# Will this change to a Trainium2 kernel pass its check?

The kernel runs 3 model parts in a row (eva02, sana, gemma270) on the 8 cores of one Trainium2 chip. It is written with Tile and Bass and kept as a source tree under src/, which a build step joins into one file. The check builds it, runs it in the instruction-level simulator with the race detector on, and compares the outputs with a reference. The source before the change passes.

## The change

~~~diff
--- a/src/common/arena.py
+++ b/src/common/arena.py
@@ -2,13 +2,14 @@
 FP32, BF16 = mybir.dt.float32, mybir.dt.bfloat16
 WIDTH = {FP32: 4, BF16: 2}
 BASE, END = 16512, 228320
-SLOT_BYTES, SLOTS = 6912, 15
+MAIL_BYTES = 7104
+SLOT_BYTES, SLOTS = 6912, 16
 REGIONS = {
     "const": 16 * 1024,
     "ring": SLOT_BYTES * SLOTS,
     "early": 34816,
-    "mail": 14464,
-    "work": END - BASE - 16 * 1024 - SLOT_BYTES * SLOTS - 34816 - 14464,
+    "mail": MAIL_BYTES,
+    "work": END - BASE - 16 * 1024 - SLOT_BYTES * SLOTS - 34816 - MAIL_BYTES,
 }
 def region_start(name):
     at = BASE
--- a/src/eva02/attend.py
+++ b/src/eva02/attend.py
@@ -55,16 +55,18 @@
             inst = m.nc.vector.tensor_scalar(dst, ps, bias, None, OP.add)
         L.mixT_at.append(lane.mark(inst))
         m.bank_free(L.mixT_at[-1], half)
-def run(m, L, cols):
+def run(m, L, cols, after_rows):
+    L.rounds = 0
     for tile in range(8):
-        peaks.find(m, L, 0, tile, 2 * (tile % 3))
+        peaks.find(m, L, 0, tile, 2 * (tile % 3), by_act=tile % 2 == 1)
         if tile == 4:
             peaks.to_row(m, L, 0, 0, 6)
-    peaks.find(m, L, 1, 0, 2 * (8 % 3))
+    peaks.find(m, L, 1, 0, 4)
     peaks.to_row(m, L, 0, 1, 7)
-    peaks.find(m, L, 1, 1, 2 * (9 % 3))
+    after_rows()
     scores(m, L, 0)
     scores(m, L, 1)
+    peaks.find(m, L, 1, 1, 6)
     for step in range(16):
         values(m, L, step)
         if step < 6:
--- a/src/eva02/layer.py
+++ b/src/eva02/layer.py
@@ -10,7 +10,7 @@
     L.va_ones = pool.mark(g.memset(L.va, 1.0))
 def begin(m, L):
     L.rstd_at, L.z_at, L.turned, L.hT_at = {}, {}, {}, {0: [], 1: []}
-    L.raw_at, L.swapped, L.turns, L.arm_at, L.row_at, L.peak_at, L.mix_at = {}, {}, 0, {}, {}, {}, {}
+    L.raw_at, L.products_at, L.turn_free, L.turns, L.arm_at, L.row_at, L.peak_at, L.mix_at = {}, {}, [None, None], 0, {}, {}, {}, {}
     L.p_at, L.p_free = [None] * 3, [None] * 3
 def projections(m, L, cols):
     act, dve = m.act, m.dve
@@ -26,21 +26,22 @@
     qkv.project(m, L, "q", 0, cols)
     qkv.project(m, L, "k", 0, cols)
     norm_in.transposes(m, L, 1)
+    for n in "qk":
+        rope.products(m, L, n, 0)
     norm_in.leave(m, L, 1, cols, [act, dve, act, dve])
     qkv.project_v(m, L, 0)
+    for n in "qk":
+        rope.combine(m, L, n, 0)
+    qkv.project(m, L, "k", 1, cols)
     qkv.keep_v(m, L, 0)
-    for n in "qk":
-        rope.swap(m, L, n, 0)
-        rope.turn(m, L, n, 0)
-    qkv.project(m, L, "k", 1, cols)
+    rope.products(m, L, "k", 1)
     qkv.project(m, L, "q", 1, cols)
-    rope.swap(m, L, "k", 1)
+    rope.combine(m, L, "k", 1)
+    rope.products(m, L, "q", 1)
     qkv.project_v(m, L, 1)
     m.stream.done("e_qkv", L.v_done)
     L.early_free = [L.v_done]
-    rope.swap(m, L, "q", 1)
-    rope.turn(m, L, "k", 1)
-    rope.turn(m, L, "q", 1)
+    rope.combine(m, L, "q", 1)
     qkv.keep_v(m, L, 1)
 def rest(m, L, cols, rows, with_half):
     marks = project.project(m, L, rows)
--- a/src/eva02/peaks.py
+++ b/src/eva02/peaks.py
@@ -1,17 +1,27 @@
 from concourse import mybir
 OP = mybir.AluOpType
+LOWEST = -3.0e38
 ROW = (64, 0)
-def find(m, L, h, tile, pair):
+def find(m, L, h, tile, pair, by_act=False):
     q, k = L.arm["q"], L.arm["k"]
     for half in range(2):
         m.pe.wait(L.arm_at["q", tile // 4], L.arm_at["k", half])
         m.bank_wait(pair + half)
         rhs = k[:, h, half * 512 : half * 512 + 512]
         inst = m.nc.tensor.matmul(m.psum.bank(pair + half), q[:, h, tile * 128 : (tile + 1) * 128], rhs, start=True, stop=True)
-    m.dve.wait(m.pe.mark(inst))
-    both = m.psum.banks(pair, 2).rearrange("p a b -> p (a b)")
-    inst = m.nc.vector.tensor_reduce(L.peak[:, h, tile : tile + 1], both, mybir.AxisListType.X, OP.max)
-    mark = L.peak_at[h, tile] = m.dve.mark(inst)
+    done, both = m.pe.mark(inst), m.psum.banks(pair, 2).rearrange("p a b -> p (a b)")
+    peak = L.peak[:, h, tile : tile + 1]
+    if by_act:
+        slot = L.p[:, L.rounds % 3, :]
+        m.act.wait(done, L.p_free[L.rounds % 3])
+        mark = m.act.mark(m.nc.scalar.copy(slot, both))
+        m.dve.wait(mark)
+        inst = m.nc.vector.tensor_scalar(slot, slot, LOWEST, LOWEST, OP.max, OP.max, accum_out=peak)
+        L.p_free[L.rounds % 3] = L.peak_at[h, tile] = m.dve.mark(inst)
+        L.rounds += 1
+    else:
+        m.dve.wait(done)
+        mark = L.peak_at[h, tile] = m.dve.mark(m.nc.vector.tensor_reduce(peak, both, mybir.AxisListType.X, OP.max))
     m.bank_free(mark, pair, pair + 1)
 def to_row(m, L, h, half, bank):
     tiles = range(half * 4, half * 4 + 4)
--- a/src/eva02/qkv.py
+++ b/src/eva02/qkv.py
@@ -26,10 +26,10 @@
     L.v_done = m.pe.mark(inst)
 def keep_v(m, L, g):
     bank = BANKS["v", g]
-    m.dve.wait(L.v_done, L.va_ones)
+    m.act.wait(L.v_done, L.va_ones)
     src = m.psum.bank(bank).rearrange("p (t h e) -> p t h e", t=4, h=2)
     for h in range(2):
-        mark = m.dve.mark(m.nc.vector.tensor_copy(L.va[:, g * 4 : g * 4 + 4, h, 0:64], src[:, :, h, :]))
+        mark = m.act.mark(m.nc.scalar.copy(L.va[:, g * 4 : g * 4 + 4, h, 0:64], src[:, :, h, :]))
     m.bank_free(mark, bank)
     L.va_at = mark
 
--- a/src/eva02/rope.py
+++ b/src/eva02/rope.py
@@ -1,26 +1,26 @@
 from concourse import mybir
 from src.eva02.qkv import BANKS
 OP = mybir.AluOpType
-def swap(m, L, n, g):
-    bank = BANKS[n, g]
-    m.pe.wait(L.raw_at[n, g], m.const["eye_at"])
+def products(m, L, n, g):
+    x = L.raw[n][:, g * 512 : (g + 1) * 512]
+    v, dve = m.nc.vector, m.dve
+    dve.wait(L.raw_at[n, g], L.trig_ready, L.turn_free[L.turns % 2])
+    slot = L.turns % 2
+    at = slice(g * 512, (g + 1) * 512)
+    dve.mark(v.tensor_tensor(L.t1[:, slot, :], x, L.cosT[:, at], OP.mult))
+    L.products_at[n, g] = (slot, dve.mark(v.tensor_tensor(L.t2[:, slot, :], x, L.sinT[:, at], OP.mult)))
+    L.turns += 1
+def combine(m, L, n, g):
+    bank, at, t = BANKS[n, g], slice(g * 512, (g + 1) * 512), m.nc.tensor
+    slot, done = L.products_at[n, g]
+    m.pe.wait(done, m.const["eye_at"])
     m.bank_wait(bank)
-    x = L.raw[n][:, g * 512 : (g + 1) * 512]
-    L.swapped[n, g] = m.pe.mark(m.nc.tensor.matmul(m.psum.bank(bank), m.const["swap"], x, start=True, stop=True))
-def turn(m, L, n, g):
-    bank, at = BANKS[n, g], g * 512
-    x = L.raw[n][:, at : at + 512]
-    v, dve = m.nc.vector, m.dve
-    slot = L.turns % 2
-    dve.wait(L.raw_at[n, g], L.trig_ready)
-    a = dve.mark(v.tensor_tensor(L.t1[:, slot, :], x, L.cosT[:, at : at + 512], OP.mult))
-    dve.wait(L.swapped[n, g])
-    b = dve.mark(v.tensor_tensor(L.t2[:, slot, :], m.psum.bank(bank), L.sinT[:, at : at + 512], OP.mult))
-    m.bank_free(b, bank)
-    dve.wait(a, b, L.arm_filled)
-    for h in range(2):
-        rows = slice(h * 64, h * 64 + 64)
-        done = dve.mark(v.tensor_tensor(L.arm[n][rows, h, at : at + 512], L.t1[rows, slot, :], L.t2[rows, slot, :], OP.add))
-    L.turns += 1
-    L.arm_at[n, g] = done
+    t.matmul(m.psum.bank(bank), m.const["eye"], L.t1[:, slot, :], start=True, stop=False)
+    summed = L.turn_free[slot] = m.pe.mark(t.matmul(m.psum.bank(bank), m.const["swap"], L.t2[:, slot, :], start=False, stop=True))
+    m.act.wait(summed, L.arm_filled)
+    a = m.act.mark(m.nc.scalar.copy(L.arm[n][0:64, 0, at], m.psum.bank(bank)[0:64, :]))
+    m.dve.wait(summed, L.arm_filled)
+    b = m.dve.mark(m.nc.vector.tensor_copy(L.arm[n][64:128, 1, at], m.psum.bank(bank)[64:128, :]))
+    m.bank_free([a, b], bank)
+    L.arm_at[n, g] = [a, b]
 
--- a/src/gemma270/plan.py
+++ b/src/gemma270/plan.py
@@ -40,8 +40,8 @@
         self.fin = w.put("fin", [128, C.KT, C.TOKENS], FP32)
         self.out16 = w.put("out16", [128, C.KT, C.TOKENS], BF16)
         self.rows = w.put("rows", [128, C.D], BF16)
-        self.all = s.place("g_all", [128, 8, C.KT, 2], FP32, "mail", 11552)
-        self.parts = s.place("g_parts", [128, 8, C.KT * C.TOKENS], FP32, "mail", 11904)
+        self.all = s.place("g_all", [128, 8, C.KT, 2], FP32, "mail", 3904)
+        self.parts = s.place("g_parts", [128, 8, C.KT * C.TOKENS], FP32, "mail", 4256)
 def cols():
     n = lambda x: "gemma270_" + x
     return [(n("g_a"), 5), (n("g_a2"), 5), (n("g_m"), 5), (n("g_m2"), 5), (n("g_qn"), 2), (n("g_kn"), 2), (n("cos"), 1), (n("sin"), 1)]
--- a/src/schedule.py
+++ b/src/schedule.py
@@ -49,20 +49,18 @@
         tokens.tables(m, E)
         cols.turn(3)
         eva02.projections(m, E, cols)
-        rows.clear()
-        rows.load(m.pool, "e", EVA_ROWS)
-        scols.load(m.pool)
-        rows.load(m.pool, "s", SANA_ROWS)
-        gcols.load(m.pool)
-        attend.run(m, E, cols)
+        attend.run(m, E, cols, rows.clear)
         m.preload("Silu")
+        m.stream.issue(upto=m.stream.loads[15].name)
+        load_cache(m, G, E.early_free)
+        rows.load(m.sp, "all", EVA_ROWS + SANA_ROWS)
+        scols.load(m.sp)
+        gcols.load(m.sp)
         project.trade(m, E)
         scols.turn(3)
         gcols.turn(4)
         eva02.rest(m, E, cols, rows, lambda half, mark: norm_in.moments(m, S, half, mark))
-        m.stream.issue(upto="e_up5")
-        load_cache(m, G, E.early_free)
-        m.stream.issue(upto="s_o2")
+        m.stream.issue(upto="s_up0")
     with m.section("sana"):
         m.preload("Gelu_apprx_tanh")
         there = []
~~~

## Review

The diff cuts the mail region from 14464 to 7104 bytes and adds a sixteenth ring slot, yet moves placements of gemma270/plan.py alone. Which other placements in src/ name the mail region, at which offsets, and which lines use SLOTS or the stream's issue and done?

~~~text
$ grep -rnE '"mail"|SLOTS|SLOT_BYTES|stream\.(issue|done|loads)|"early"' src
src/sana/project.py:12:        m.stream.done(f"s_o{c}", done)
src/sana/plan.py:27:        self.shares = m.sbuf.place("s_shares", [128, 8, C.SHARE], FP32, "mail", 2048)
src/sana/plan.py:28:        self.state = m.sbuf.place("s_state", [128, 8 * C.SHARE], BF16, "mail", 2048 + 8 * C.SHARE * 4)
src/sana/ffn.py:13:        m.stream.done(f"s_up{c}", done)
src/sana/ffn.py:38:        m.stream.done(f"s_down{i}", marks[2])
src/sana/qkv.py:11:    m.stream.done(f"s_{n}{c}", done)
src/sana/qkv.py:42:        m.stream.done(f"s_q{c}", done)
src/schedule.py:63:        m.stream.issue(upto="e_up5")
src/schedule.py:65:        m.stream.issue(upto="s_o2")
src/schedule.py:74:        m.stream.issue()
src/common/arena.py:5:SLOT_BYTES, SLOTS = 6912, 15
src/common/arena.py:8:    "ring": SLOT_BYTES * SLOTS,
src/common/arena.py:9:    "early": 34816,
src/common/arena.py:10:    "mail": 14464,
src/common/arena.py:11:    "work": END - BASE - 16 * 1024 - SLOT_BYTES * SLOTS - 34816 - 14464,
src/common/stream.py:10:        ring = m.sbuf.place("ring", [128, arena.SLOTS, arena.SLOT_BYTES // 2], BF16, "ring", 0)
src/common/stream.py:11:        self.slots = [ring[:, i, :] for i in range(arena.SLOTS)]
src/common/stream.py:12:        self.sems = [m.tc.alloc_semaphore(f"slot{i}") for i in range(arena.SLOTS)]
src/common/stream.py:13:        self.level = [0] * arena.SLOTS
src/common/stream.py:18:            load.slot = i % arena.SLOTS
src/common/stream.py:41:            if i >= arena.SLOTS:
src/common/stream.py:42:                lane.wait(self.loads[i - arena.SLOTS].freed)
src/gemma270/plan.py:9:        self.k = s.place("g_k", [128, C.SEQS, C.TILES, 2, 128], BF16, "early", 0)
src/gemma270/plan.py:10:        self.v = s.place("g_v", [128, C.SEQS, C.TILES, 2, 128], BF16, "early", 17408)
src/gemma270/plan.py:43:        self.all = s.place("g_all", [128, 8, C.KT, 2], FP32, "mail", 11552)
src/gemma270/plan.py:44:        self.parts = s.place("g_parts", [128, 8, C.KT * C.TOKENS], FP32, "mail", 11904)
src/eva02/layer.py:39:    m.stream.done("e_qkv", L.v_done)
src/eva02/project.py:19:        m.stream.done(f"e_o{i}", marks[1])
src/eva02/plan.py:7:        self.x = place("e_x", [128, 8, C.D], BF16, "early", 0)
src/eva02/plan.py:8:        self.hT = place("e_hT", [128, C.KT, C.TOKENS], BF16, "early", 16384)
src/eva02/plan.py:28:        self.recv = place("e_recv", [128, 8, 128], BF16, "mail", 0)
src/eva02/ffn.py:20:            m.stream.done(f"e_{n}{c}", marks[n])
src/eva02/ffn.py:53:        m.stream.done(f"e_down{i}", marks[1])
~~~

Mail is also named by sana/plan.py lines 27 and 28 (s_shares at 2048, s_state behind it) and eva02/plan.py line 28 (e_recv at 0), neither touched by the diff. How large in terms of C.SHARE are s_shares and s_state in src/sana/plan.py, with g_all now beginning at 3904?

~~~text
$ cat -n src/sana/plan.py | sed -n '1,50p'
1	from src.common.arena import BF16, FP32, Shelf
2	from src.common.stream import Load
3	from src.sana import config as C
4	Y0_AT = 32768
5	class Plan:
6	    def __init__(self, m, y0):
7	        self.y0 = y0
8	        w = Shelf(m.sbuf, "s", "work")
9	        self.z = w.put("z", [128, C.D], BF16)
10	        self.hT = w.put("hT", [128, C.KT, 128], BF16)
11	        self.x1 = w.put("x1", [128, C.D], FP32)
12	        self.mix = w.put("mix", [128, C.D], BF16)
13	        self.mixT = w.put("mixT", [128, C.KT, 128], BF16)
14	        self.part = w.put("part", [128, 8 * C.SHARE], FP32)
15	        self.total = w.put("total", [128, C.SHARE], BF16)
16	        self.den = w.put("den", [128, 4, C.GROUPS], FP32)
17	        self.shelf = w
18	        mark = w.at + 1024
19	        w2 = Shelf(m.sbuf, "s", "work", mark)
20	        self.k = w2.put("k", [128, C.D], BF16)
21	        self.v = w2.put("v", [128, C.HEADS, C.WITH_SUM], BF16)
22	        self.qT = w2.put("qT", [128, C.KT, 128], BF16)
23	        assert w2.at <= Y0_AT, w2.at
24	        w3 = Shelf(m.sbuf, "s", "work", mark)
25	        self.hidT = w3.put("hidT", [128, C.HID_KT, 128], BF16)
26	        self.y = w3.put("y", [128, C.D], BF16)
27	        self.shares = m.sbuf.place("s_shares", [128, 8, C.SHARE], FP32, "mail", 2048)
28	        self.state = m.sbuf.place("s_state", [128, 8 * C.SHARE], BF16, "mail", 2048 + 8 * C.SHARE * 4)
29	def ktiles(w, a, b):
30	    return w[:, a:b].rearrange("(k p) n -> p k n", p=128)
31	def loads(ins):
32	    w = {k: ins["sana_w_" + k] for k in ("q", "k", "v", "o", "mup", "mdown")}
33	    out = []
34	    for n in "kvqo":
35	        for c in range(C.CHUNKS):
36	            out.append(Load(f"s_{n}{c}", [(0, [128, C.KT, C.CHUNK], ktiles(w[n], c * C.CHUNK, (c + 1) * C.CHUNK))]))
37	    for c, (a, b) in enumerate(C.UP):
38	        out.append(Load(f"s_up{c}", [(0, [128, C.KT, b - a], ktiles(w["mup"], a, b))]))
39	    for i in range(7):
40	        out.append(Load(f"s_down{i}", [(0, [128, 3, C.D], ktiles(w["mdown"][i * 384 : (i + 1) * 384, :], 0, C.D))]))
41	    tail = [(0, [128, C.D], w["mdown"][2688:2816, :]), (C.D, [C.LAST, C.D], w["mdown"][2816:2880, :])]
42	    out.append(Load("s_down7", tail))
43	    return out
~~~

Those lines leave the number SHARE open, since it comes from src/sana/config.py; s_shares takes 32 bytes and s_state 16 bytes per unit of it. The first grep put the ring, its semaphores and the wait on freed in src/common/stream.py. In which order are loads issued, on which queue, and does issue(upto=loads[15].name) wait on a slot or assume a prior done?

~~~text
$ cat -n src/common/stream.py | sed -n '1,62p'
1	from src.common import arena
2	from src.common.arena import BF16
3	class Load:
4	    def __init__(self, name, parts):
5	        self.name, self.parts = name, parts
6	        self.ready = self.freed = self.slot = None
7	class Stream:
8	    def __init__(self, m):
9	        self.m = m
10	        ring = m.sbuf.place("ring", [128, arena.SLOTS, arena.SLOT_BYTES // 2], BF16, "ring", 0)
11	        self.slots = [ring[:, i, :] for i in range(arena.SLOTS)]
12	        self.sems = [m.tc.alloc_semaphore(f"slot{i}") for i in range(arena.SLOTS)]
13	        self.level = [0] * arena.SLOTS
14	        self.loads, self.issued, self.by_name = [], 0, {}
15	    def plan(self, loads):
16	        for load in loads:
17	            i = len(self.loads)
18	            load.slot = i % arena.SLOTS
19	            self.level[load.slot] += 16 * len(load.parts)
20	            load.ready = (self.sems[load.slot], self.level[load.slot], None)
21	            self.loads.append(load)
22	            self.by_name[load.name] = load
23	    def view(self, load, part):
24	        at, shape, _ = load.parts[part]
25	        n = 1
26	        for d in shape[1:]:
27	            n *= d
28	        flat = self.slots[load.slot][0 : shape[0], at : at + n]
29	        return flat if len(shape) == 2 else flat.rearrange("p (a b) -> p a b", b=shape[2])
30	    def use(self, name, part=0):
31	        load = self.by_name[name]
32	        self.m.pe.wait(load.ready)
33	        return self.view(load, part)
34	    def done(self, name, mark):
35	        self.by_name[name].freed = mark
36	    def issue(self, upto=None, queue=None):
37	        lane = queue or self.m.sp
38	        while self.issued < len(self.loads):
39	            i = self.issued
40	            load = self.loads[i]
41	            if i >= arena.SLOTS:
42	                lane.wait(self.loads[i - arena.SLOTS].freed)
43	            for part, (_, _, source) in enumerate(load.parts):
44	                lane.e.dma_start(out=self.view(load, part), in_=source).then_inc(self.sems[load.slot], 16)
45	            self.issued += 1
46	            if load.name == upto:
47	                return
~~~

issue runs on m.sp unless a queue is given; from index 16 on it waits on the freed mark of the load sixteen places back, and the number 16 comes from SLOTS. Line 6 starts freed as None, and done (line 35) stores the mark. In src/schedule.py, in which order are the loads planned and issued, and what surrounds the hunk, including rows, scols and load_cache?

~~~text
$ cat -n src/schedule.py | sed -n '1,80p'
1	from src.common import consts, order
2	from src.common.arena import Shelf
3	from src.common.exchange import Exchange
4	from src.common.machine import Machine
5	from src.common.stream import Stream
6	from src.eva02 import attend, layer as eva02, project, tokens
7	from src.eva02.plan import Plan as EvaPlan, loads as eva_loads
8	from src.gemma270 import cache, layer as gemma, tables as gemma_tables
9	from src.gemma270.plan import Plan as GemmaPlan, cols as gemma_cols, load_cache, loads as gemma_loads
10	from src.sana import layer as sana, norm_in
11	from src.sana.plan import Plan as SanaPlan, loads as sana_loads
12	EVA_COLS = [("eva02_g_a", 8), ("eva02_b_a", 8), ("eva02_g_m", 8), ("eva02_b_m", 8), ("eva02_g_hid", 21), ("eva02_b_hid", 21), ("eva02_b_q", 1), ("eva02_b_k", 1), ("eva02_b_v", 1)]
13	SANA_COLS = [("sana_g_a", 9), ("sana_b_a", 9), ("sana_g_m", 9), ("sana_b_m", 9), ("sana_b_q", 9), ("sana_b_mup", 23)]
14	EVA_ROWS = [("eva02_b_gate", 0, 0, 0), ("eva02_b_up", 32, 0, 0), ("eva02_b_o", 96, 0, 0), ("eva02_b_down", 96, 0, 1024)]
15	SANA_ROWS = [("sana_b_k", 64, 0, 0), ("sana_b_v", 64, 0, 1152), ("sana_b_o", 0, 1, 0), ("sana_b_mdown", 32, 1, 0)]
16	def store(nc, out, sent, own):
17	    for rows, target in order.halves(own, order.blocks(out[:, :])[0]):
18	        nc.sync.dma_start(out=target, in_=rows)
19	    target = out[:, :].rearrange("(i s r) d -> i s r d", s=8, r=2)
20	    source = sent.rearrange("(s r i) d -> i s r d", s=8, r=2)
21	    nc.sync.dma_start(out=target[:, 1:8], in_=source[:, 1:8], cond=nc.sync.partition_id() == 0)
22	def program(tc, ins, outs):
23	    nc = tc.nc
24	    y0_all = nc.dram_tensor("y0_all", [1024, 1024], outs[0].dtype)[:, :]
25	    y1_all = nc.dram_tensor("y1_all", [1024, 1152], outs[0].dtype)[:, :]
26	    m = Machine(tc, ins)
27	    m.stream, m.exchange = Stream(m), Exchange(m)
28	    m.stream.plan(eva_loads(ins) + sana_loads(ins) + gemma_loads(ins))
29	    E = EvaPlan(m)
30	    S = SanaPlan(m, E.y)
31	    G = GemmaPlan(m, S.y)
32	    shelf = Shelf(m.sbuf, "c", "const")
33	    consts.place(m, shelf)
34	    cols = consts.Columns(m, shelf, "e", EVA_COLS)
35	    scols = consts.Columns(m, shelf, "s", SANA_COLS)
36	    gcols = consts.Columns(m, shelf, "g", gemma_cols())
37	    rows = consts.Rows(m, shelf, 2688, 2)
38	    with m.section("eva02"):
39	        consts.load(m, m.act)
40	        tokens.load_trig(m, E)
41	        tokens.load_all(m, E)
42	        consts.build(m)
43	        for x in (cols, scols, gcols):
44	            x.clear()
45	        cols.load(m.act)
46	        eva02.begin(m, E)
47	        eva02.fill(m, E)
48	        tokens.load_own(m, E)
49	        tokens.tables(m, E)
50	        cols.turn(3)
51	        eva02.projections(m, E, cols)
52	        rows.clear()
53	        rows.load(m.pool, "e", EVA_ROWS)
54	        scols.load(m.pool)
55	        rows.load(m.pool, "s", SANA_ROWS)
56	        gcols.load(m.pool)
57	        attend.run(m, E, cols)
58	        m.preload("Silu")
59	        project.trade(m, E)
60	        scols.turn(3)
61	        gcols.turn(4)
62	        eva02.rest(m, E, cols, rows, lambda half, mark: norm_in.moments(m, S, half, mark))
63	        m.stream.issue(upto="e_up5")
64	        load_cache(m, G, E.early_free)
65	        m.stream.issue(upto="s_o2")
66	    with m.section("sana"):
67	        m.preload("Gelu_apprx_tanh")
68	        there = []
69	        def while_state_travels():
70	            gemma_tables.build(m, G, gcols)
71	            for i in range(len(cache.GROUPS)):
72	                cache.turn_keys(m, G, i, 3 + i % 4, (m.act, m.dve)[i % 2])
73	        sana.run(m, S, scols, rows, lambda: there.append(m.exchange.to_first("y0", y0_all, E.y, E.y_at)), while_state_travels)
74	        m.stream.issue()
75	        m.exchange.await_at_first(there[0], y0_all)
76	    store(nc, outs[0], y0_all, E.y)
77	    with m.section("gemma270_attention"):
78	        m.preload("Exp")
79	        gemma.attention(m, G, S.y_at, lambda: there.append(m.exchange.to_first("y1", y1_all, S.y, [S.y_at])))
80	        m.exchange.await_at_first(there[1], y1_all)
~~~

The stream's lines left open what lane.wait does with an empty freed mark, or with a nested list of marks such as the diff's arm_at pair. The first grep shows the wait called on lanes, and the diff calls m.pe.wait with lists. How do wait, mark, bank_wait and bank_free in src/common/machine.py treat None and lists, and which engines do they order?

~~~text
$ cat -n src/common/machine.py | sed -n '1,80p'
1	from contextlib import contextmanager
2	from concourse import mybir
3	from src.common import arena
4	class Lane:
5	    def __init__(self, tc, engine, name):
6	        self.e = engine
7	        self.sem = tc.alloc_semaphore(f"{name}_count")
8	        self.n, self.seen, self.section = 0, {}, None
9	    def enter(self, section):
10	        self.n, self.section = 0, section
11	        self.seen = {k: v for k, v in self.seen.items() if k[1] is None}
12	    def mark(self, inst):
13	        inst.then_inc(self.sem, 1)
14	        self.n += 1
15	        return (self.sem, self.n, self.section)
16	    @property
17	    def so_far(self):
18	        return (self.sem, self.n, self.section)
19	    def wait(self, *marks):
20	        for m in marks:
21	            if isinstance(m, list):
22	                self.wait(*m)
23	            elif m is not None and m[2] in (None, self.section):
24	                sem, value, section = m
25	                key = (id(sem), section)
26	                if self.seen.get(key, 0) < value:
27	                    self.e.wait_ge(sem, value)
28	                    self.seen[key] = value
29	class Batch:
30	    def __init__(self, tc, name):
31	        self.sem = tc.alloc_semaphore(name)
32	        self.n = 0
33	    def add(self, lane, out, in_):
34	        lane.e.dma_start(out=out, in_=in_).then_inc(self.sem, 16)
35	        self.n += 16
36	    @property
37	    def all(self):
38	        return (self.sem, self.n, None)
39	class Machine:
40	    def __init__(self, tc, ins):
41	        nc = tc.nc
42	        self.tc, self.nc, self.ins = tc, nc, ins
43	        self.pe = Lane(tc, nc.tensor, "pe")
44	        self.act = Lane(tc, nc.scalar, "act")
45	        self.dve = Lane(tc, nc.vector, "dve")
46	        self.pool = Lane(tc, nc.gpsimd, "pool")
47	        self.sp = Lane(tc, nc.sync, "sp")
48	        self.lanes = (self.pe, self.act, self.dve, self.pool, self.sp)
49	        self.sbuf = arena.Sbuf(nc)
50	        self.psum = arena.Psum(nc)
51	        self.const = {}
52	        self.stream = None
53	        self.exchange = None
54	    @contextmanager
55	    def section(self, name):
56	        done = {}
57	        for lane in self.lanes:
58	            lane.enter(name)
59	        self.psum.free = [None] * 8
60	        before = {i.name for i in self.nc.all_instructions()}
61	        with self.tc.tile_critical(name=name, done=done):
62	            self.also = {}
63	            yield self
64	            body = [i for i in self.nc.all_instructions() if i.name not in before]
65	            mine = [*self.sbuf.touched(body), self.psum.t[:]]
66	            for lane in self.lanes[:4]:
67	                if lane.n:
68	                    done[(lane.sem, lane.n)] = mine
69	            for (sem, value, _), tensors in self.also.items():
70	                done[(sem, value)] = tensors
71	    def preload(self, function):
72	        self.nc.scalar.preload_act_table(getattr(mybir.ActivationFunctionType, function))
73	    def bank_wait(self, bank):
74	        self.pe.wait(self.psum.free[bank])
75	    def bank_free(self, mark, *banks):
76	        for b in banks:
77	            self.psum.free[b] = mark
~~~

Lane.wait skips None and unfolds lists (lines 19 to 24), so an unset freed mark means no wait. Hazards: ring reuse, row loads on SP, mail overlap, rope sign after swapping products, L.p shared by peaks and scores, banks 6 and 7, early overwritten by load_cache. In src/eva02/attend.py, which banks, L.p slots and peaks do scores and values use, and on which waits?

~~~text
$ cat -n src/eva02/attend.py | sed -n '1,80p'
1	from concourse import mybir
2	from src.eva02 import peaks
3	OP = mybir.AluOpType
4	ACT = mybir.ActivationFunctionType
5	SUM_BANKS = {0: (4, 5), 1: (6, 7)}
6	def scores(m, L, step):
7	    h, tile = divmod(step, 8)
8	    pair = 2 * (step % 2)
9	    for half in range(2):
10	        m.pe.wait(L.row_at[h, half])
11	        m.bank_wait(pair + half)
12	        lhs = L.arm["k"][:, h, tile * 128 : (tile + 1) * 128]
13	        inst = m.nc.tensor.matmul(m.psum.bank(pair + half), lhs, L.arm["q"][:, h, half * 512 : half * 512 + 512], start=True, stop=True)
14	    m.act.wait(m.pe.mark(inst), L.p_free[step % 3])
15	    src = m.psum.banks(pair, 2).rearrange("p a b -> p (a b)")
16	    mark = m.act.mark(m.nc.scalar.activation(L.p[:, step % 3, :], src, ACT.Exp, bias=m.const["zero"][:, 0:1], scale=0.125))
17	    m.bank_free(mark, pair, pair + 1)
18	    L.p_at[step % 3] = mark
19	def values(m, L, step):
20	    h, tile = divmod(step, 8)
21	    m.pe.wait(L.p_at[step % 3], L.va_at)
22	    for q in range(8):
23	        bank = SUM_BANKS[h][q // 4]
24	        first = tile == 0 and q % 4 == 0
25	        if first:
26	            m.bank_wait(bank)
27	        out = m.psum.bank(bank)[:, (q % 4) * 65 : (q % 4) * 65 + 65]
28	        lhs = L.p[:, step % 3, q * 128 : (q + 1) * 128]
29	        inst = m.nc.tensor.matmul(out, lhs, L.va[:, tile, h, 0:65], start=first, stop=tile == 7, skip_group_check=True)
30	    L.p_free[step % 3] = m.pe.mark(inst)
31	def divide(m, L, h):
32	    v, dve = m.nc.vector, m.dve
33	    dve.wait(L.p_free[(h * 8 + 7) % 3])
34	    for half in range(2):
35	        bank = SUM_BANKS[h][half]
36	        src = m.psum.bank(bank, 260).rearrange("p (q e) -> p q e", e=65)
37	        over = L.over[:, h, half * 4 : half * 4 + 4]
38	        dve.wait(dve.mark(v.reciprocal(over, src[:, :, 64])))
39	        dst = L.mix[:, half * 4 : half * 4 + 4, h * 64 : h * 64 + 64]
40	        L.mix_at[h, half] = dve.mark(v.tensor_tensor(dst, src[:, :, 0:64], over.unsqueeze(2).to_broadcast([128, 4, 64]), OP.mult))
41	        m.bank_free(L.mix_at[h, half], bank)
42	def turn_mix(m, L, cols):
43	    L.mixT_at = []
44	    for half, lane in ((0, m.act), (1, m.dve)):
45	        m.pe.wait(L.mix_at[0, half], L.mix_at[1, half])
46	        m.bank_wait(half)
47	        ps = m.psum.half_words(half, 512)
48	        for i in range(4):
49	            inst = m.nc.tensor.transpose(ps[:, i * 128 : (i + 1) * 128], L.mix[:, half * 4 + i, :], m.const["eye"])
50	        lane.wait(m.pe.mark(inst))
51	        dst, bias = L.mixT[:, half * 512 : half * 512 + 512], cols.col("eva02_b_v", 0)
52	        if lane is m.act:
53	            inst = m.nc.scalar.activation(dst, ps, ACT.Identity, bias=bias, scale=1.0)
54	        else:
55	            inst = m.nc.vector.tensor_scalar(dst, ps, bias, None, OP.add)
56	        L.mixT_at.append(lane.mark(inst))
57	        m.bank_free(L.mixT_at[-1], half)
58	def run(m, L, cols):
59	    for tile in range(8):
60	        peaks.find(m, L, 0, tile, 2 * (tile % 3))
61	        if tile == 4:
62	            peaks.to_row(m, L, 0, 0, 6)
63	    peaks.find(m, L, 1, 0, 2 * (8 % 3))
64	    peaks.to_row(m, L, 0, 1, 7)
65	    peaks.find(m, L, 1, 1, 2 * (9 % 3))
66	    scores(m, L, 0)
67	    scores(m, L, 1)
68	    for step in range(16):
69	        values(m, L, step)
70	        if step < 6:
71	            scores(m, L, step + 2)
72	            peaks.find(m, L, 1, step + 2, 6)
73	        elif step == 6:
74	            peaks.to_row(m, L, 1, 0, 6)
75	            peaks.to_row(m, L, 1, 1, 7)
76	            scores(m, L, 8)
77	        elif step == 7:
78	            scores(m, L, 9)
79	            divide(m, L, 0)
80	        elif step < 14:
~~~

Banks and L.p close on lines 10 to 18 and 30: score 0 waits p_free[0] that the last ACT round sets, and find on banks 6 and 7 waits bank_wait. Row loading is still open. How is the swap constant formed in src/common/consts.py, and where does Rows start?

~~~text
$ grep -rnE '.*' src/common/consts.py
1:import numpy as np
2:from concourse import mybir
3:from src.common.arena import BF16, FP32, Shelf
4:from src.common.machine import Batch
5:OP = mybir.AluOpType
6:def swap_matrix():
7:    p = np.zeros((128, 128), np.float32)
8:    for i in range(0, 128, 2):
9:        p[i + 1, i] = -1.0
10:        p[i, i + 1] = 1.0
11:    return p
12:def place(m, shelf):
13:    c = m.const
14:    c["raw"] = shelf.put("raw", [128, 256], FP32)
15:    c["eye32"] = c["raw"][:, 0:128]
16:    c["pair"] = shelf.put("pair", [128, 256], BF16)
17:    c["eye"], c["swap"] = c["pair"][:, 0:128], c["pair"][:, 128:256]
18:    for name, n, dtype in (("ones", 128, BF16), ("ones32", 128, FP32), ("zero", 8, FP32), ("minus_half", 16, FP32), ("spare", 8, FP32)):
19:        c[name] = shelf.put(name, [128, n], dtype)
20:    c["hot"] = shelf.put("hot", [128, 4, 128], BF16)
21:def load(m, lane):
22:    table = m.nc.inline_tensor(np.concatenate([np.eye(128, dtype=np.float32), swap_matrix()], axis=1), name="eye_swap")
23:    m.preload("Exp")
24:    batch = Batch(m.tc, "eye_load")
25:    batch.add(lane, m.const["raw"], table[:, :])
26:    m.const["eye32_at"] = batch.all
27:def build(m):
28:    nc, c = m.nc, m.const
29:    for name, value in (("ones", 1.0), ("ones32", 1.0), ("zero", 0.0), ("minus_half", -0.5)):
30:        c["ones_at"] = m.pool.mark(nc.gpsimd.memset(c[name], value))
31:    m.pool.wait(c["ones_at"])
32:    m.pool.mark(nc.gpsimd.tensor_tensor(c["spare"][:, 0:1], c["ones32"][:, 0:1], c["minus_half"][:, 0:1], OP.pow))
33:    hot = c["hot"]
34:    m.dve.wait(m.dve.mark(nc.vector.memset(hot, 0.0)))
35:    for i in range(4):
36:        c["hot_at"] = m.dve.mark(nc.vector.memset(hot[32 * i : 32 * i + 1, i, :], 1.0))
37:    m.dve.wait(c["eye32_at"])
38:    c["eye_at"] = m.dve.mark(nc.vector.tensor_copy(c["pair"], c["raw"]))
39:class Rows:
40:    def __init__(self, m, shelf, width, slots):
(95 lines in all)
~~~

The grep showed swap_matrix signed, -1 at [i+1, i] and +1 at [i, i+1] (lines 8 to 10), so swapping after the sine product keeps the result if both members of a pair share one sine; it stopped at line 40, just after Rows starts on line 39. Which engine and marks stand in Rows and Columns, and does Rows.load accept an extra name and the SP queue?

~~~text
$ cat -n src/common/consts.py | sed -n '39,95p'
39	class Rows:
40	    def __init__(self, m, shelf, width, slots):
41	        self.m, self.width = m, width
42	        self.t = shelf.put("rows", [128, slots, width], BF16)
43	        self.at, self.batch = {}, {}
44	    def clear(self):
45	        self.zeroed = self.m.pool.mark(self.m.nc.gpsimd.memset(self.t, 0.0))
46	    def load(self, lane, group, names):
47	        batch = self.batch.setdefault(group, Batch(self.m.tc, f"rows_{group}"))
48	        lane.wait(self.zeroed)
49	        for name, part, slot, col in names:
50	            source = self.m.ins[name]
51	            n = source.shape[0]
52	            batch.add(lane, self.t[part : part + 1, slot, col : col + n], source[:].unsqueeze(0))
53	            self.at[name] = (part, slot, col, group)
54	    def row(self, name, a, b):
55	        part, slot, col, group = self.at[name]
56	        self.m.pe.wait(*(x.all for x in self.batch.values()), self.m.const["hot_at"])
57	        return self.m.const["hot"][:, part // 32, :], self.t[:, slot, col + a : col + b]
58	class Columns:
59	    def __init__(self, m, shelf, group, names):
60	        self.m, self.at, self.group = m, {}, group
61	        total = 0
62	        for name, n in names:
63	            self.at[name] = (total, n)
64	            total += n
65	        self.total = total
66	        self.raw = shelf.put(f"stage_{group}", [128, 128], BF16)
67	        self.t = shelf.put(f"cols_{group}", [128, total], FP32)
68	    def clear(self):
69	        self.zeroed = self.m.pool.mark(self.m.nc.gpsimd.memset(self.raw, 0.0))
70	    def load(self, lane):
71	        batch = Batch(self.m.tc, f"cols_{self.group}")
72	        lane.wait(self.zeroed)
73	        for name, (at, n) in self.at.items():
74	            source = self.m.ins[name]
75	            if len(source.shape) == 2:
76	                source = source[0, :]
77	            whole = source.shape[0] // 128
78	            batch.add(lane, self.raw[at : at + whole, :], source[0 : whole * 128].rearrange("(n p) -> n p", p=128))
79	            if whole < n:
80	                rest = source[whole * 128 :]
81	                batch.add(lane, self.raw[at + whole : at + n, 0 : rest.shape[0]], rest.unsqueeze(0))
82	        self.loaded = batch.all
83	    def turn(self, bank):
84	        m = self.m
85	        m.pe.wait(self.loaded, m.const["eye_at"])
86	        m.bank_wait(bank)
87	        out = m.psum.half_words(bank, self.total)
88	        done = m.pe.mark(m.nc.tensor.transpose(out, self.raw[0 : self.total, :], m.const["eye"][0 : self.total, 0 : self.total]))
89	        m.act.wait(done)
90	        self.ready = m.act.mark(m.nc.scalar.copy(self.t, out))
91	        m.bank_free(self.ready, bank)
92	    def col(self, name, i):
93	        at, n = self.at[name]
94	        assert i < n
95	        return self.t[:, at + i : at + i + 1]
~~~

Rows.row waits for the batch totals of each group (line 56), and Rows.load waits the pool memset (line 48), so row loads on SP keep their guard. The size of s_shares and s_state is still open. What do src/sana/config.py and other lines give for SHARE, and who writes and reads shares and state?

~~~text
$ grep -rnE 'SHARE|GROUPS *=|WITH_SUM *=|HEADS *=|\.shares|S\.state|L\.state|\.parts\b|G\.all|L\.all\b|^ *(KT|TOKENS|D)\b.*=|def place|assert|sinT|t1 =|t2 =|\.swapped|raw_at|turned|early_free|E\.x|L\.x\b' src
src/sana/mix.py:6:    return m.exchange.spread("shares", L.shares, L.part, [L.part_at], rearrange="R p (S c) -> S p R c")
src/sana/mix.py:10:        inst = m.nc.vector.tensor_reduce(L.total, L.shares.rearrange("p r c -> p c r"), mybir.AxisListType.X, OP.add)
src/sana/mix.py:11:    L.state_at = m.exchange.spread("state", L.state, L.total, [m.dve.mark(inst)], repeat="R p c -> S p (R c)")
src/sana/mix.py:14:    m.pe.wait(L.state_at, L.qT_at)
src/sana/mix.py:21:            inst[j] = t.matmul(m.psum.bank(j)[:, at], L.qT[rows, g, :], L.state[rows, at], start=True, stop=True)
src/sana/config.py:1:D, HID, HEADS, HEAD = 1152, 2880, 36, 32
src/sana/config.py:3:KT = D // 128
src/sana/config.py:9:WITH_SUM = HEAD + 1
src/sana/config.py:10:GROUPS = HEADS // 4
src/sana/config.py:12:SHARE = -(-STATE // 8)
src/sana/norm_in.py:9:def turned(m, L, cols):
src/sana/layer.py:5:    norm_in.turned(m, L, cols)
src/sana/layer.py:14:    mix.shares(m, L)
src/sana/layer.py:16:    project.turned(m, L, cols)
src/sana/project.py:21:def turned(m, L, cols):
src/sana/plan.py:14:        self.part = w.put("part", [128, 8 * C.SHARE], FP32)
src/sana/plan.py:15:        self.total = w.put("total", [128, C.SHARE], BF16)
src/sana/plan.py:23:        assert w2.at <= Y0_AT, w2.at
src/sana/plan.py:27:        self.shares = m.sbuf.place("s_shares", [128, 8, C.SHARE], FP32, "mail", 2048)
src/sana/plan.py:28:        self.state = m.sbuf.place("s_state", [128, 8 * C.SHARE], BF16, "mail", 2048 + 8 * C.SHARE * 4)
src/sana/ffn.py:12:        done = dense.turned(m, bank, lambda k, t: w[:, k, t], lambda k: L.hT[:, k, :], tiles, range(C.KT), lambda k: L.h2T_at[k])
src/sana/qkv.py:41:        done = dense.turned(m, c, lambda k, t: w[:, k, t * 128 : (t + 1) * 128], lambda k: L.hT[:, k, :], range(3), range(C.KT))
src/schedule.py:64:        load_cache(m, G, E.early_free)
src/common/arena.py:25:        assert nc.sbuf_base == END, nc.sbuf_base
src/common/arena.py:26:    def place(self, name, shape, dtype, region, offset):
src/common/arena.py:30:        assert offset % 32 == 0 and offset + n <= REGIONS[region], f"{name}: {offset}+{n} > {REGIONS[region]}"
src/common/stream.py:5:        self.name, self.parts = name, parts
src/common/stream.py:19:            self.level[load.slot] += 16 * len(load.parts)
src/common/stream.py:24:        at, shape, _ = load.parts[part]
src/common/stream.py:43:            for part, (_, _, source) in enumerate(load.parts):
src/common/consts.py:12:def place(m, shelf):
src/common/consts.py:94:        assert i < n
src/common/dense.py:13:def turned(m, bank, lhs, rhs, tiles, ks, ready=lambda k: None):
src/common/exchange.py:10:    assert kept.bit_count() == ENGINES
src/gemma270/config.py:1:D, HEADS, HEAD, FFN_OWN = 640, 4, 256, 256
src/gemma270/config.py:5:KT = D // 128
src/gemma270/config.py:8:TOKENS = SEQS * CORES
src/gemma270/project.py:26:        "xm", L.all.rearrange("p r k b -> p r (k b)"), L.xm.rearrange("p k b -> p (k b)"), [done], repeat="R p c -> S p R c"
src/gemma270/plan.py:44:        self.parts = s.place("g_parts", [128, 8, C.KT * C.TOKENS], FP32, "mail", 11904)
src/gemma270/ffn.py:9:    done = rms.square(m, sq, L.all, L.all_at)
(73 lines in all)
~~~

The grep named STATE over 8 as SHARE but did not print config line 11, so its number was not shown; arena.py line 30 asserts that a placement fits its region. A further hazard is that L.p is now written in the peak phase and t1, t2 feed PE. Which dtypes, sizes and shared bytes do p, t1, t2, raw and arm have in src/eva02/plan.py?

~~~text
$ cat -n src/eva02/plan.py | sed -n '1,60p'
1	from src.common.arena import BF16, FP32, Shelf
2	from src.eva02 import config as C
3	from src.common.stream import Load
4	class Plan:
5	    def __init__(self, m):
6	        s, place = m.sbuf, m.sbuf.place
7	        self.x = place("e_x", [128, 8, C.D], BF16, "early", 0)
8	        self.hT = place("e_hT", [128, C.KT, C.TOKENS], BF16, "early", 16384)
9	        w = Shelf(s, "e", "work")
10	        self.cosT = w.put("cosT", [128, C.TOKENS], BF16)
11	        self.sinT = w.put("sinT", [128, C.TOKENS], BF16)
12	        self.raw = {"q": w.put("qb", [128, C.TOKENS], BF16), "k": w.put("kb", [128, C.TOKENS], BF16)}
13	        self.t1 = w.put("t1", [128, 2, 512], BF16)
14	        self.t2 = w.put("t2", [128, 2, 512], BF16)
15	        self.arm = {"q": w.put("qa", [128, 2, C.TOKENS], BF16), "k": w.put("ka", [128, 2, C.TOKENS], BF16)}
16	        self.va = w.put("va", [128, 8, 2, 66], BF16)
17	        self.p = w.put("p", [128, 3, C.TOKENS], BF16)
18	        self.peak = w.put("peak", [128, 2, 8], FP32)
19	        self.peak16 = w.put("peak16", [128, 2, 8], BF16)
20	        self.over = w.put("over", [128, 2, 8], FP32)
21	        self.mix = w.put("mix", [128, 8, 128], BF16)
22	        self.trig = w.put("trig", [128, 2, 8, 32], BF16)
23	        self.stats = w.put("stats", [128, 8, 2, 6], FP32)
24	        self.mv = w.put("mv", [128, 8, 2], FP32)
25	        self.rstd = w.put("rstd", [128, 8], FP32)
26	        self.mixT = place("e_mixT", [128, C.TOKENS], BF16, "work", 38368)
27	        self.own = place("e_own", [128, C.D], BF16, "work", 40416)
28	        self.recv = place("e_recv", [128, 8, 128], BF16, "mail", 0)
29	        f = Shelf(s, "f", "work")
30	        self.x1 = f.put("x1", [128, C.D], FP32)
31	        self.z = f.put("z", [128, C.D], BF16)
32	        self.zT = f.put("zT", [128, C.KT, 128], BF16)
33	        self.silu = f.put("silu", [128, 2, C.CHUNK], FP32)
34	        self.hid = f.put("hid", [128, C.HID], FP32)
35	        self.zh = f.put("zh", [128, C.HID], BF16)
36	        self.zhT = f.put("zhT", [128, C.HID_KT, 128], BF16)
37	        self.y = f.put("y", [128, C.D], BF16)
38	        self.ffn_shelf = f
39	def ktiles(w, a, b):
40	    return w[:, a:b].rearrange("(k p) n -> p k n", p=128)
41	def loads(ins):
42	    w = {k: ins["eva02_w_" + k] for k in ("q", "k", "v", "o", "gate", "up", "down")}
43	    out = [Load("e_qkv", [(i * 1024, [128, 8, 128], ktiles(w[n], 0, 128)) for i, n in enumerate("qkv")])]
44	    for i, (a, b) in enumerate(((0, 3), (3, 6), (6, 8))):
45	        out.append(Load(f"e_o{i}", [(0, [128, b - a, C.D], ktiles(w["o"][a * 128 : b * 128, :], 0, C.D))]))
46	    for c in range(C.HID_CHUNKS):
47	        for n in ("gate", "up"):
48	            out.append(Load(f"e_{n}{c}", [(0, [128, C.KT, C.CHUNK], ktiles(w[n], c * C.CHUNK, (c + 1) * C.CHUNK))]))
49	    for i in range(7):
50	        out.append(Load(f"e_down{i}", [(0, [128, 3, C.D], ktiles(w["down"][i * 384 : (i + 1) * 384, :], 0, C.D))]))
51	    return out
~~~

p, t1, t2, raw and arm are BF16, and p has bytes of its own on that shelf; e_up5 is index 15 by lines 43 to 48. The diff moves keep_v(0) behind project k 1. Which banks does BANKS give v 0, k 1 and q 0, and does the code that fills sinT give both members of a pair one sine?

~~~text
$ grep -rnE 'BANKS\b|sinT|trig|bank = |raw_at|^ +\("[qkv]|turned|banks = ' src/eva02
src/eva02/tokens.py:13:def load_trig(m, L):
src/eva02/tokens.py:14:    b = Batch(m.tc, "trig")
src/eva02/tokens.py:16:        b.add(m.act, L.trig[:, i, :, :].rearrange("p j d -> p (j d)"), m.ins[name][:, :].rearrange("(p j) d -> p (j d)", j=8))
src/eva02/tokens.py:17:    L.trig_at = b.all
src/eva02/tokens.py:27:    m.pool.wait(L.trig_at)
src/eva02/tokens.py:31:            src = L.trig[:, i, :, :].unsqueeze(3).to_broadcast([128, 8, 32, 2])
src/eva02/tokens.py:34:    for i, dst in enumerate((L.cosT, L.sinT)):
src/eva02/tokens.py:35:        bank = 4 + 2 * i
src/eva02/tokens.py:45:            L.trig_ready = m.act.mark(m.nc.scalar.copy(out, src[:, h, :, :]))
src/eva02/tokens.py:46:        m.bank_free(L.trig_ready, bank, bank + 1)
src/eva02/norm_in.py:25:        L.turned[g, i] = turn.blocks(m, 4 * g + i, sources, [L.z_at[g * 4 + t] for t in range(4)])
src/eva02/norm_in.py:33:        L.hT_at[g] += turn.out_scaled(m, lane, 4 * g + i, pieces, L.turned[g, i])
src/eva02/layer.py:12:    L.rstd_at, L.z_at, L.turned, L.hT_at = {}, {}, {}, {0: [], 1: []}
src/eva02/layer.py:13:    L.raw_at, L.swapped, L.turns, L.arm_at, L.row_at, L.peak_at, L.mix_at = {}, {}, 0, {}, {}, {}, {}
src/eva02/rope.py:2:from src.eva02.qkv import BANKS
src/eva02/rope.py:5:    bank = BANKS[n, g]
src/eva02/rope.py:6:    m.pe.wait(L.raw_at[n, g], m.const["eye_at"])
src/eva02/rope.py:11:    bank, at = BANKS[n, g], g * 512
src/eva02/rope.py:15:    dve.wait(L.raw_at[n, g], L.trig_ready)
src/eva02/rope.py:18:    b = dve.mark(v.tensor_tensor(L.t2[:, slot, :], m.psum.bank(bank), L.sinT[:, at : at + 512], OP.mult))
src/eva02/plan.py:11:        self.sinT = w.put("sinT", [128, C.TOKENS], BF16)
src/eva02/plan.py:22:        self.trig = w.put("trig", [128, 2, 8, 32], BF16)
src/eva02/ffn.py:12:        banks = PAIRS[c % 3]
src/eva02/attend.py:5:SUM_BANKS = {0: (4, 5), 1: (6, 7)}
src/eva02/attend.py:23:        bank = SUM_BANKS[h][q // 4]
src/eva02/attend.py:35:        bank = SUM_BANKS[h][half]
src/eva02/qkv.py:3:BANKS = {("q", 0): 0, ("k", 0): 1, ("v", 0): 2, ("q", 1): 3, ("k", 1): 4, ("v", 1): 5}
src/eva02/qkv.py:5:    bank = BANKS[n, g]
src/eva02/qkv.py:15:    L.raw_at[n, g] = mark
src/eva02/qkv.py:17:    bank = BANKS["v", g]
src/eva02/qkv.py:28:    bank = BANKS["v", g]
~~~

BANKS gives six distinct banks (qkv.py line 3: v 0 on 2, k 1 on 4), so the later keep_v(0) loses no bank, and tokens.py line 31 repeats each angle for its pair. The peaks by ACT still rest on the accumulating tensor_scalar. Where do the library lines tie accum_out to op1, here max, or to a start value?

~~~text
$ grep -rnE 'accum.{0,100}(op1|reduc|init|scalar2)|(op1|reduc|init|scalar2).{0,100}accum' lib/concourse
(library or docs, not printed)
~~~

The grep pointed to bass.py line 993 but did not show which instruction that line describes, so the reduction and start value of tensor_scalar stay open; max and LOWEST in both places likely suit tensor_scalar too. SHARE's number and the engines of trade and rest also stay open. Does the check on the changed kernel show a fault in any of these?

## Verdict

1. Change: sixteen ring slots, smaller mail, rope swapped after the products, half the head 0 peaks through ACT and L.p, row and column loads moved from Pool to SP and behind attend.run, cache loads moved ahead of trade.
2. Ring: issue waits on freed of index i-SLOTS (stream.py 41-42). By eva02/plan.py 43-48 e_up5 is index 15, so loads[15] needs no wait. s_up0 follows s_o2 by one place, so it waits on the load that s_o2 waited on with fifteen slots; rest is built before that issue.
3. SP: the rows wait for a pool memset (consts.py 48), and row waits for every batch (56). Early: load_cache keeps the v_done wait. Engines of trade and rest were not read; open, likely harmless.
4. Rope: swap is signed (consts.py 8-10) and each angle is repeated for its pair (tokens.py 31), so the order does not matter. turn_free guards t1 and t2; arm_at carries both writers, and Lane.wait unfolds lists.
5. Banks: qkv.py 3 gives six distinct banks, so the later keep_v(0) is safe.
6. L.p: BF16 with bytes of its own on its shelf; p_free orders the ACT rounds and scores (attend.py 14). Banks 6 and 7 use bank_wait.
7. Mail: arena.py 30 asserts the bounds, but overlap of g_all with s_state depends on SHARE, whose number was not read; open, likely ending below 3904.
8. Weightiest: the accum_out reduction by op1. bass.py 993 was not tied to tensor_scalar; open, likely correct. No step fires.

Forecast: passes.

## The check

~~~text
tile_stack_eva02_sana_gemma270.py: 40 modules, 1663 lines
Relative error of output 0 in the simulator: 4.629e-03
Relative error of output 1 in the simulator: 4.217e-03
Relative error of output 2 in the simulator: 5.546e-03
1 passed
~~~

## What the pass rests on

The check passed with relative errors from 4.217e-03 to 5.546e-03, so neither the accumulating maximum nor mail overlap broke the result. The diff's by_act branch hands p from ACT to DVE with one wait, and p_free hands it back. In src/eva02/peaks.py as changed, which lines order the copy, the maximum and to_row, and does another wait repeat m.dve.wait(mark)?

~~~text
$ cat -n src/eva02/peaks.py | sed -n '1,50p'
1	from concourse import mybir
2	OP = mybir.AluOpType
3	LOWEST = -3.0e38
4	ROW = (64, 0)
5	def find(m, L, h, tile, pair, by_act=False):
6	    q, k = L.arm["q"], L.arm["k"]
7	    for half in range(2):
8	        m.pe.wait(L.arm_at["q", tile // 4], L.arm_at["k", half])
9	        m.bank_wait(pair + half)
10	        rhs = k[:, h, half * 512 : half * 512 + 512]
11	        inst = m.nc.tensor.matmul(m.psum.bank(pair + half), q[:, h, tile * 128 : (tile + 1) * 128], rhs, start=True, stop=True)
12	    done, both = m.pe.mark(inst), m.psum.banks(pair, 2).rearrange("p a b -> p (a b)")
13	    peak = L.peak[:, h, tile : tile + 1]
14	    if by_act:
15	        slot = L.p[:, L.rounds % 3, :]
16	        m.act.wait(done, L.p_free[L.rounds % 3])
17	        mark = m.act.mark(m.nc.scalar.copy(slot, both))
18	        m.dve.wait(mark)
19	        inst = m.nc.vector.tensor_scalar(slot, slot, LOWEST, LOWEST, OP.max, OP.max, accum_out=peak)
20	        L.p_free[L.rounds % 3] = L.peak_at[h, tile] = m.dve.mark(inst)
21	        L.rounds += 1
22	    else:
23	        m.dve.wait(done)
24	        mark = L.peak_at[h, tile] = m.dve.mark(m.nc.vector.tensor_reduce(peak, both, mybir.AxisListType.X, OP.max))
25	    m.bank_free(mark, pair, pair + 1)
26	def to_row(m, L, h, half, bank):
27	    tiles = range(half * 4, half * 4 + 4)
28	    four = slice(half * 4, half * 4 + 4)
29	    m.pool.wait(L.peak_at[h, tiles[-1]])
30	    m.pe.wait(m.pool.mark(m.nc.gpsimd.tensor_copy(L.peak16[:, h, four], L.peak[:, h, four])))
31	    m.bank_wait(bank)
32	    row = slice(ROW[h], ROW[h] + 1)
33	    for i, t in enumerate(tiles):
34	        out = m.psum.bank(bank)[row, i * 128 : (i + 1) * 128]
35	        inst = m.nc.tensor.matmul(out, L.peak16[:, h, t : t + 1], m.const["eye"], start=True, stop=True)
36	    m.act.wait(m.pe.mark(inst), L.arm_filled)
37	    mark = m.act.mark(m.nc.scalar.copy(L.arm["q"][row, h, half * 512 : half * 512 + 512], m.psum.bank(bank)[row, :]))
38	    m.bank_free(mark, bank)
39	    L.row_at[h, half] = mark
~~~

Line 18 is where DVE waits for the ACT copy of the same tile, and line 16 makes ACT wait for PE's matmuls and the slot's p_free mark; the shown lines repeat the wait of line 18 nowhere. Where does the library's text name RaceCondition, and which classes have it as their base?

~~~text
$ grep -rnE 'RaceCondition|race detector|detect_race|race_detect' lib/concourse
(library or docs, not printed)
~~~

The grep named race_detector.pyi, where RaceCondition is the base of SemaphoreRace and PsumBankConflict; those lines did not show whether overlap in time or a missing order counts. The break takes line 18 of peaks.py, where DVE waits for the ACT copy. Does the run then report a race on L.p, or an unwritten read?

The new path hands scores from ACT to DVE through L.p, and line 18 of src/eva02/peaks.py makes DVE wait for the copy on line 17 before line 19 reads and rewrites the slot. The wait on line 16 holds ACT behind PE's matmuls and the slot's earlier user, and bank_free covers PSUM. Without line 18, DVE has nothing that orders tile 1's maximum behind tile 1's copy: it can start after tile 0's reduction, while ACT is still writing or has not begun. The race detector should object to the two engines on p.

~~~diff
--- a/src/eva02/peaks.py
+++ b/src/eva02/peaks.py
@@ -15,7 +15,6 @@
         slot = L.p[:, L.rounds % 3, :]
         m.act.wait(done, L.p_free[L.rounds % 3])
         mark = m.act.mark(m.nc.scalar.copy(slot, both))
-        m.dve.wait(mark)
         inst = m.nc.vector.tensor_scalar(slot, slot, LOWEST, LOWEST, OP.max, OP.max, accum_out=peak)
         L.p_free[L.rounds % 3] = L.peak_at[h, tile] = m.dve.mark(inst)
         L.rounds += 1
~~~

Data race: the run likely ends in RaceCondition on e_p, between the ACT copy of line 17 and the DVE tensor_scalar of line 19 in src/eva02/peaks.py, in the eva02 section, before any output is compared.

~~~text
tile_stack_eva02_sana_gemma270.py: 40 modules, 1662 lines
E   concourse.bass_interp.WorkerRaceCondition: Worker process crashed during simulation: 1 (exit code 1), 2 (exit code 1), 3 (exit code 1), 4 (exit code 1), 5 (exit code 1), 6 (exit code 1), 7 (exit code 1), 8 (exit code 1)
E   Worker 1 raised bass_rust.RaceCondition: Single-core race (core 0)
E   READ(timed_kernel/e_p_106) without proper synchronization with prior op WRITE(timed_kernel/e_p_106) which is Activation instruction #44, but this READ is only synchronized with Activation instructions through #40.
E   Prior Instruction I-616 : ACT TensorCopy wait:S[pe_count]>=23 out=[dt.bfloat16@timed_kernel/e_p_106_set:[[3072, 128], [1, 1024]]] in=[dt.float32@banks_set+1024:[[4096, 128], [1, 1024]]]  update:S[act_count]++1 layer=timed_kernel
E   Current Instruction I-617 : DVE TensorScalarPtr out=[dt.bfloat16@timed_kernel/e_p_106_set:[[3072, 128], [1, 1024]], dt.float32@timed_kernel/e_peak_107_set+1:[[16, 128], [1, 1]]] in=[dt.bfloat16@timed_kernel/e_p_106_set:[[3072, 128], [1, 1024]], -300000000000000000000000000000000000000, -300000000000000000000000000000000000000] op0=AluOpType.max reverse0=False op1=AluOpType.max reverse1=False apply_transpose=False is_tensor_scalar_addr=False is_scalar_tensor_tensor=False is_tensor_tensor_scan=False negate_second_output=False  update:S[dve_count]++1 layer=timed_kernel
E   Prior WRITE AP: PhysicalAccessPattern(ap=[[3072, 128], [1, 1024]], offset=0, dtype=dt.bfloat16, dynamic_ap_info=None, memref='timed_kernel/e_p_106', memsetref='timed_kernel/e_p_106_set', shape_register=None, bass_ap=None)
E   Current READ AP: PhysicalAccessPattern(ap=[[3072, 128], [1, 1024]], offset=0, dtype=dt.bfloat16, dynamic_ap_info=None, memref='timed_kernel/e_p_106', memsetref='timed_kernel/e_p_106_set', shape_register=None, bass_ap=None)
E   Shadow view of prior WRITE:513
E   Shadow view of current READ:513
E   Prior Instruction Traceback:
E     File "test_sim_stack_eva02_sana_gemma270.py", line 1161, in test_tile_stack_eva02_sana_gemma270
E       _rtest()
E     File "test_sim_stack_eva02_sana_gemma270.py", line 867, in test_tile_stack_eva02_sana_gemma270
E       _ret = tile_stack_eva02_sana_gemma270_kernel(tc, ins, outs)
E     File "src/main.py:10, in tile_stack_eva02_sana_gemma270_kernel
E       schedule__program(tc, ins, outs)
E     File "src/schedule.py:52, in schedule__program
E       eva02_attend__run(m, E, cols, rows.clear)
E     File "src/eva02/attend.py:61, in eva02_attend__run
E       eva02_peaks__find(m, L, 0, tile, 2 * (tile % 3), by_act=tile % 2 == 1)
E     File "src/eva02/peaks.py:17, in eva02_peaks__find
E       mark = m.act.mark(m.nc.scalar.copy(slot, both))
E   Current Instruction Traceback:
E     File "test_sim_stack_eva02_sana_gemma270.py", line 1161, in test_tile_stack_eva02_sana_gemma270
E       _rtest()
E     File "test_sim_stack_eva02_sana_gemma270.py", line 867, in test_tile_stack_eva02_sana_gemma270
E       _ret = tile_stack_eva02_sana_gemma270_kernel(tc, ins, outs)
E     File "src/main.py:10, in tile_stack_eva02_sana_gemma270_kernel
E       schedule__program(tc, ins, outs)
E     File "src/schedule.py:52, in schedule__program
E       eva02_attend__run(m, E, cols, rows.clear)
E     File "src/eva02/attend.py:61, in eva02_attend__run
E       eva02_peaks__find(m, L, 0, tile, 2 * (tile % 3), by_act=tile % 2 == 1)
E     File "src/eva02/peaks.py:18, in eva02_peaks__find
E       inst = m.nc.vector.tensor_scalar(slot, slot, eva02_peaks__LOWEST, eva02_peaks__LOWEST, eva02_peaks__OP.max, eva02_peaks__OP.max, accum_out=peak)
E   caused by RuntimeError: in instruction I-617: OpDebugInfo(OpDebugInfoData { op_name: None, tensorizer_id: None, filename: Some("tile_stack_eva02_sana_gemma270.py"), lineno: Some(551), bass_funcname: Some("eva02_peaks__find"), kernel_name: Some("test_tile_stack_eva02_sana_gemma270:timed_kernel"), 
E   (The other workers' errors are in this exception's `raised`, and on stderr.)
1 failed
~~~

## Why

In the changed src/eva02/peaks.py, ACT copies the scores of tiles 1, 3, 5 and 7 of head 0 into a slot of L.p (line 17), and DVE waits for that copy's mark on act_count (line 18) before it takes the maximum in place (line 19). The changed kernel passed. With line 18 alone removed, all eight workers crashed; worker 1 reported RaceCondition on e_p: the copy was Activation instruction #44, while the DVE read was synchronized only through #40. This isolates that wait; the runs do not isolate the ring, rope, row-loading or mail changes.

In the versions that passed, each engine reading what ACT wrote into L.p waited for ACT's mark first, and the version where DVE lacked that wait ended in RaceCondition.

Read before the verdict: src/sana/plan.py:1-50, src/common/stream.py:1-62, src/schedule.py:1-80, src/common/machine.py:1-80, src/eva02/attend.py:1-80, src/common/consts.py:39-95, src/eva02/plan.py:1-60.
